# Will this change to a Trainium2 kernel pass its check?

The kernel runs 3 model parts in a row (gemma1b, dsv2, olmo1) on the 8 cores of one Trainium2 chip. It is written with Tile and Bass and kept as a source tree under src/, which a build step joins into one file. The check builds it, runs it in the instruction-level simulator with the race detector on, and compares the outputs with a reference. The source before the change passes.

## The change

~~~diff
--- a/src/olmo1/project.py
+++ b/src/olmo1/project.py
@@ -11,7 +11,7 @@
     k.pool.wait(k.pool.last)
     k.m["ones_f"] = k.pool.done(k.nc.gpsimd.memset(sb.tiny("ones_f", [128, 1], F32)[:], 1.0))
 def send(k):
-    k.m["y1T"] = k.exchange.gather(k.sb["y1T"][:], k.sb["y1b"][:, :, 0:48], "R p m t -> S p R m t", after=[k.m["y1b", 0, 1]])
+    k.m["y1T"] = k.exchange.gather(k.sb["y1T"][:], k.sb["y1b"][:, :, 0:48], "R p m t -> S p R m t", after=[k.m["y1b", 0, 1], k.m["xg", 1]])
 def center(k, bank):
     sb, y = k.sb, k.sb["y1T"][:].rearrange("p r m t -> p (r m) t")
     mean, t = column_sums(k, bank, [y[:, j, :] for j in range(16)], sb["over2048"][:], [k.m["y1T"], k.m["over2048"]])
--- a/src/phases/last.py
+++ b/src/phases/last.py
@@ -18,18 +18,19 @@
     for j in range(6):
         up(0, j)
     mlp.silu(k, 0)
+    mlp.product(k, 0)
+    up(1, 0)
+    down(0, 0, 1, 2, 3, banks=(5, 6, 7, 5))
     out.w_o(k, 1, 4)
-    mlp.product(k, 0)
     out.residual(k, 1, 4)
     project.prepare(k)
-    down(0, 0, 1, 2, 3, banks=(5, 6, 7, 5))
     out.send(k, 1, 4)
     k.m["kT free"] = [k.m["up done", 2], k.m["rows", "y0_0"], k.m["rows", "y0_1"]]
     inputs.load_keys(k, 0, k.m["query", 1, 1])
     for i in range(3):
         inputs.load_projection(k, i, k.m["down 1", 2])
     inputs.load_keys(k, 1, [k.m["kn", 1, 1], k.m["d_v", 1], k.m["d_out", 1]])
-    up(1, 0), up(1, 1)
+    up(1, 1)
     turn_keys(k, (4, 5), 0, 1)
     up(1, 2), up(1, 3)
     turn_keys(k, (4, 5), 2, 3)
@@ -39,7 +40,7 @@
     finish.turn_rows(k, 2, (4, 5))
     mlp.finish(k, 0, 6)
     project.send(k)
-    inputs.load_wo(k, k.m["y1b", 0, 1])
+    inputs.load_wo(k, [k.m["y1b", 0, 1], k.m["d_mix", 1].read])
     inputs.load_values(k, 2, k.m["y0 read"])
     inputs.load_values(k, 3, ())
     mlp.product(k, 1)
@@ -49,9 +50,9 @@
     out.end_scales(k, 1, 5)
     act_tables.use(k, "exp")
     up(2, 0)
-    project.center(k, 4)
     up(2, 1)
     turn_keys(k, (6, 7), 4, 5)
+    project.center(k, 4)
     for i in range(3):
         project.project(k, i, 5)
     project.token_scales(k, 4)
~~~

## Review

The diff reorders product, up, down, w_o and residual in src/phases/last.py and moves project.center. This look at the phase file asks what stands around its three hunks, which banks each step names, and which helpers the calls up, down and turn_keys go through.

~~~text
$ cat -n src/phases/last.py | sed -n '1,80p'
1	from src.common import act_tables
2	from src.common.warm import warm
3	from src.dsv2 import mlp, out, rows
4	from src.gemma1b import finish
5	from src.olmo1 import attend, inputs, project
6	from src.olmo1 import out as o_out
7	from src.phases.keys import turn_keys
8	from src.phases.mlp import UP
9	def dsv2_mlp_and_olmo1(k):
10	    up = lambda g, j: mlp.up_tile(k, g, j, UP[j % 2])
11	    def down(g, *quads, banks=(0, 1, 2, 3)):
12	        for n in quads:
13	            mlp.down(k, g, n // 2, n % 2, banks[n], n % 2 == 1)
14	    act_tables.use(k, "silu")
15	    out.start_scales(k, 0)
16	    warm(k, 5, 5)
17	    out.end_scales(k, 0, 5)
18	    for j in range(6):
19	        up(0, j)
20	    mlp.silu(k, 0)
21	    out.w_o(k, 1, 4)
22	    mlp.product(k, 0)
23	    out.residual(k, 1, 4)
24	    project.prepare(k)
25	    down(0, 0, 1, 2, 3, banks=(5, 6, 7, 5))
26	    out.send(k, 1, 4)
27	    k.m["kT free"] = [k.m["up done", 2], k.m["rows", "y0_0"], k.m["rows", "y0_1"]]
28	    inputs.load_keys(k, 0, k.m["query", 1, 1])
29	    for i in range(3):
30	        inputs.load_projection(k, i, k.m["down 1", 2])
31	    inputs.load_keys(k, 1, [k.m["kn", 1, 1], k.m["d_v", 1], k.m["d_out", 1]])
32	    up(1, 0), up(1, 1)
33	    turn_keys(k, (4, 5), 0, 1)
34	    up(1, 2), up(1, 3)
35	    turn_keys(k, (4, 5), 2, 3)
36	    inputs.load_keys(k, 2, k.m["keys read", 0])
37	    up(1, 4), up(1, 5)
38	    mlp.silu(k, 1)
39	    finish.turn_rows(k, 2, (4, 5))
40	    mlp.finish(k, 0, 6)
41	    project.send(k)
42	    inputs.load_wo(k, k.m["y1b", 0, 1])
43	    inputs.load_values(k, 2, k.m["y0 read"])
44	    inputs.load_values(k, 3, ())
45	    mlp.product(k, 1)
46	    out.start_scales(k, 1)
47	    down(1, 0, 1, 2, 3)
48	    finish.send_rows(k)
49	    out.end_scales(k, 1, 5)
50	    act_tables.use(k, "exp")
51	    up(2, 0)
52	    project.center(k, 4)
53	    up(2, 1)
54	    turn_keys(k, (6, 7), 4, 5)
55	    for i in range(3):
56	        project.project(k, i, 5)
57	    project.token_scales(k, 4)
58	    turn_keys(k, (6, 7), 6, 7)
59	    inputs.load_values(k, 1, k.m["keys read", 1])
60	    up(2, 2)
61	    project.rotate(k, 4, 5)
62	    mlp.finish(k, 1, 4)
63	    turn_keys(k, (6, 7), 8, 9, 10, 11)
64	    inputs.load_values(k, 0, k.m["keys read", 2])
65	    rows.rows(k, 0, 5)
66	    for name in ("y0_0", "y0_1", "y0_2", "y1_0"):
67	        k.finished.output(k.sp, name)
68	    attend.scores(k, 0, 96, 4)
69	    up(2, 3)
70	    attend.turn_scores(k, 4, 5, 6)
71	    attend.softmax(k, 5, 6)
72	    up(2, 4)
73	    up(2, 5)
74	    attend.turn_probs(k, 5, 6)
75	    act_tables.use(k, "silu")
76	    mlp.silu(k, 2)
77	    mlp.product(k, 2)
78	    attend.mix(k, 0, 96, 4)
79	    down(2, 0, 1, 2, 3)
80	    o_out.w_o(k, 4)
~~~

src/phases/last.py lines 9-80 show down(0) on banks 5, 6, 7, 5 at line 25, out.w_o and out.residual with bank 4 at lines 21 and 23, and helpers in src/dsv2/mlp.py and out.py. This look asks where the functions of the reordered calls, load_wo, and the tiles d_mix, y1b, y1T and xg are defined and used.

~~~text
$ grep -rnE 'd_mix|y1b|y1T|xg|^UP|load_wo|def (w_o|residual|send|down|up_tile|silu|product|gather)\b' src
src/olmo1/inputs.py:13:def load_wo(k, after):
src/olmo1/project.py:13:def send(k):
src/olmo1/project.py:14:    k.m["y1T"] = k.exchange.gather(k.sb["y1T"][:], k.sb["y1b"][:, :, 0:48], "R p m t -> S p R m t", after=[k.m["y1b", 0, 1]])
src/olmo1/project.py:16:    sb, y = k.sb, k.sb["y1T"][:].rearrange("p r m t -> p (r m) t")
src/olmo1/project.py:17:    mean, t = column_sums(k, bank, [y[:, j, :] for j in range(16)], sb["over2048"][:], [k.m["y1T"], k.m["over2048"]])
src/olmo1/project.py:18:    k.dve.wait(k.m["y1T"], t)
src/olmo1/plan.py:6:    at = row("C", 0, ("o_v0", [128, 64, 128], BF), ("y1T", [128, 8, 2, 48], BF), ("o_c", [128, 16, 48], BF), ("o_sq", [128, 16, 48], BF),
src/olmo1/out.py:3:def w_o(k, bank):
src/olmo1/out.py:11:    k.m["y2b"] = k.banks.free[bank] = tt(k.dve, y2[:], out, sb["y1b"][:, :, 0:48], ALU.add)
src/gemma1b/mlp.py:4:def up_tile(k, g, j, banks):
src/gemma1b/finish.py:21:def send(k, g, bank):
src/gemma1b/out.py:79:def send(k, g, after=()):
src/phases/last.py:11:    def down(g, *quads, banks=(0, 1, 2, 3)):
src/phases/last.py:42:    inputs.load_wo(k, k.m["y1b", 0, 1])
src/phases/mlp.py:5:UP = ((0, 2), (1, 3))
src/phases/attention.py:104:def residual(k):
src/phases/dsv2.py:27:        inputs.load_up(k, "up", 12, k.m["d_mix", 0])
src/phases/dsv2.py:29:        inputs.load_down(k, range(6), k.m["xg", 0])
src/common/exchange.py:25:    def gather(self, out, in_, word=None, after=()):
src/dsv2/mlp.py:6:    k.pe.wait(k.m["d_pad"], k.m[w], k.m["xg", h], k.banks.free[bank])
src/dsv2/mlp.py:8:        t = mm(k, k.banks.acc(bank, 128, n), k.sb[w][:, FF * kt + h0 : FF * kt + h0 + 128], k.sb[f"xg{h}"][:, kt // 2, 128 * (kt % 2) + c0 : 128 * (kt % 2) + c0 + n],
src/dsv2/mlp.py:19:def up_tile(k, g, j, banks):
src/dsv2/mlp.py:27:def silu(k, g, j0=0, j1=6):
src/dsv2/mlp.py:32:def product(k, g, j0=0, j1=6):
src/dsv2/mlp.py:37:def down(k, g, i, quad, bank, on_act):
src/dsv2/mlp.py:64:    e = k.banks.free[bank] = tt(k.dve, sb["y1b"][:, tile_, cols], y, sb["x2"][:, tile_, cols], ALU.add)
src/dsv2/mlp.py:66:        k.m["y1b", g, i] = e
src/dsv2/rows.py:4:    k.pe.wait([k.m["y1b", g, m] for g in ((0, 1), (2,))[tile] for m in tiles], k.banks.free[bank])
src/dsv2/rows.py:6:        t = turn(k, k.banks.turn(bank, 128, 128, 128 * (m - first)), sb["y1b"][:, m, cols], k.c["ident"], mark=True)
src/dsv2/plan.py:14:        ("d_t2", [128, 128], F32), ("d_cosT", [128, 256], BF), ("d_sinT", [128, 256], BF), ("d_mix_src", [128, 2, 128], BF),
src/dsv2/plan.py:20:        ("d_probT0", [128, 2, 128], BF), ("d_v", [128, 2, 256], BF), ("d_mix0", [128, 8, 2, 128], BF))
src/dsv2/plan.py:22:    row("D", 13312, ("d_mix1", [128, 8, 2, 128], BF))
src/dsv2/plan.py:23:    row("D", 17408, ("xg1", [128, 8, 258], BF), ("d_prob1", [128, 2, 256], F32))
src/dsv2/plan.py:24:    row("D", 27136, ("xg0", [128, 8, 258], BF), ("xg_src", [128, 2, 258], BF))
src/dsv2/plan.py:27:    row("D", 3584, ("y1_tok", [128, 2, 256], BF), *((f"d_hid{g}", [128, 6, n], BF) for g, (_, n) in enumerate(GROUPS)), ("y1b", [128, 2, 256], BF))
src/dsv2/attend.py:29:    k.act.wait(t, k.m["d_mix", 0].read if g else None)
src/dsv2/attend.py:30:    e = k.banks.free[bank] = act_copy(k, sb["d_mix_src"][:, h, :], out)
src/dsv2/attend.py:32:        k.m["d_mix", g] = k.exchange.gather(sb[f"d_mix{g}"][:], sb["d_mix_src"][:], "R p h t -> S p R h t", after=[e, k.m["y0b", 2] if g else None])
src/dsv2/out.py:8:def w_o(k, g, bank):
src/dsv2/out.py:10:    k.pe.wait(k.m["d_mix", g], k.m["loaded", "d_wo"], k.banks.free[bank])
(49 lines in all)
~~~

The calls out.w_o, out.residual and out.send come from src/dsv2/out.py by the import at src/phases/last.py line 3. This look asks which engines, banks, tiles and waits those three functions use.

~~~text
$ cat -n src/dsv2/out.py | sed -n '1,60p'
1	import concourse.bass as bass
2	from src.common.kit import ALU, F32, I32, X
3	from src.common.norms import over_tokens, squares
4	from src.common.ops import copy, mm, ts, tt
5	from src.dsv2.config import EPS, YT
6	def _cols(g):
7	    return slice(128 * g, 128 * g + 128)
8	def w_o(k, g, bank):
9	    sb = k.sb
10	    k.pe.wait(k.m["d_mix", g], k.m["loaded", "d_wo"], k.banks.free[bank])
11	    for m in (0, 1):
12	        for j in range(16):
13	            k.m["d_out", g] = mm(k, k.banks.acc(bank, 128, 128, 128 * m), sb["d_wo"][:, j, 128 * m : 128 * m + 128],
14	                                 sb[f"d_mix{g}"][:, j // 2, j % 2, :], j == 0, j == 15, mark=j == 15)
15	def residual(k, g, bank):
16	    sb, dve = k.sb, k.dve
17	    shape = lambda a: a.rearrange("p (r o t) -> p r o t", r=8, o=1)
18	    dve.wait(k.m["d_out", g], k.m["gains"])
19	    for m in (0, 1):
20	        x = sb[f"yr{g}"][:, :, bass.ds((k.dve_pid * 2 + m) % YT, 1), :]
21	        a = tt(dve, shape(sb["x2"][:, m, _cols(g)]), shape(k.banks.acc(bank, 128, 128, 128 * m)), x, ALU.add)
22	    k.banks.free[bank] = k.m["x2", g] = a
23	    dve.wait(a)
24	    e = tt(dve, sb["xg_src"][:, g, 0:256].rearrange("p (m t) -> p m t", m=2), sb["x2"][:, :, _cols(g)], over_tokens(k.g["d_m"], 128), ALU.mult)
25	    k.m["xg_src", g] = e
26	    k.m["x2_sq", g] = squares(k, sb["x2"][:, :, _cols(g)], a, sb["x2_sq"][:, :, _cols(g)])
27	def send(k, g, bank):
28	    sb = k.sb
29	    k.pe.wait(k.m["x2_sq", g], k.m["ones"], k.banks.free[bank])
30	    for m in (0, 1):
31	        t = mm(k, k.banks.acc(bank, 128, 1), sb["x2_sq"][:, m, _cols(g)], sb["ones"][:, 0:1], m == 0, m == 1, mark=m == 1)
32	    k.dve.wait(t)
33	    a = k.banks.free[bank] = copy(k.dve, sb["xg_src"].bitcast(F32)[:, g, 128:129], k.banks.acc(bank, 128, 1))
34	    before = [k.m["y0b", 2]] if g else []
35	    k.m["xg", g] = k.exchange.gather(sb[f"xg{g}"].bitcast(I32)[:], sb["xg_src"].bitcast(I32)[:, g, :], "R p c -> S p R c", after=[a, k.m["xg_src", g], *before])
36	def start_scales(k, g):
37	    sb = k.sb
38	    total, scale = sb.tiny(f"x2_total{g}", [128, 1], F32), sb.tiny(f"x2_scale{g}", [128, 1], F32)
39	    k.dve.wait(k.m["xg", g])
40	    parts = sb[f"xg{g}"].bitcast(F32)[:, :, 128:129].rearrange("p r c -> p c r")
41	    a = k.dve.done(k.nc.vector.tensor_reduce(out=total[:], in_=parts, axis=X, op=ALU.add))
42	    k.dve.wait(a)
43	    a = ts(k.dve, total[:], total[:], 1.0 / 2048, ALU.mult, EPS, ALU.add)
44	    k.pool.wait(a, k.pool.last)
45	    k.m["x2_scale", g] = tt(k.pool, scale[:], total[:], sb["minus_half"][:], ALU.pow)
46	def end_scales(k, g, bank):
47	    sb, scale = k.sb, k.sb[f"x2_scale{g}"]
48	    k.pe.wait(k.m["x2_scale", g], k.m["ident_f"], k.banks.free[bank])
49	    t = mm(k, k.banks.acc(bank, 128, 128), scale[:].to_broadcast([128, 128]), sb["ident_f"][:], True, True, mark=True)
50	    k.dve.wait(t)
51	    k.m["r2", g] = k.banks.free[bank] = copy(k.dve, sb["r2"][:, _cols(g)], k.banks.acc(bank, 128, 128))
~~~

src/dsv2/out.py lines 8-35 show w_o(1) waiting for d_mix 1, d_wo and the bank, and send(1) gathering xg1 into k.m xg 1. The diff puts up(1, 0) before that send, and src/dsv2/mlp.py line 6 waits on k.m xg h. Which halves h and which earlier names do the group 1 up tile, product, down and finish need?

~~~text
$ cat -n src/dsv2/mlp.py | sed -n '1,75p'
1	from src.common.kit import ACT, ALU
2	from src.common.ops import act_copy, activate, copy, mm, tt
3	from src.dsv2.config import FF, GROUPS, HIDDEN, half
4	def _product(k, g, j, w, bank):
5	    (_, n), (h, c0), h0 = GROUPS[g], half(g), HIDDEN[j][0]
6	    k.pe.wait(k.m["d_pad"], k.m[w], k.m["xg", h], k.banks.free[bank])
7	    for kt in range(16):
8	        t = mm(k, k.banks.acc(bank, 128, n), k.sb[w][:, FF * kt + h0 : FF * kt + h0 + 128], k.sb[f"xg{h}"][:, kt // 2, 128 * (kt % 2) + c0 : 128 * (kt % 2) + c0 + n],
9	               kt == 0, kt == 15, mark=kt == 15)
10	    return t
11	def zero_rows(k):
12	    for g in range(3):
13	        for rows in (slice(32, 64), slice(64, 128)):
14	            k.pool.wait(k.pool.last)
15	            k.m["d_zeros"] = k.pool.done(k.nc.gpsimd.memset(k.sb[f"d_hid{g}"][rows, 5, :], 0.0))
16	def _a(k, g):
17	    c0 = half(g)[1]
18	    return k.sb["d_a"][:, :, c0 : c0 + GROUPS[g][1]]
19	def up_tile(k, g, j, banks):
20	    sb, (c0, n), size = k.sb, GROUPS[g], HIDDEN[j][1]
21	    for w, bank, out in (("d_gate", banks[0], _a(k, g)), ("d_up", banks[1], sb[f"d_hid{g}"])):
22	        t = _product(k, g, j, w, bank)
23	        k.dve.wait(t, k.m["r2", half(g)[0]], k.m["d_hid", 1] if g == 2 else None, k.m["d_zeros"])
24	        k.m["d_ab", g] = k.banks.free[bank] = tt(k.dve, out[0:size, j, 0:n], k.banks.acc(bank, size, n), sb["r2"][0:size, c0 : c0 + n], ALU.mult)
25	def _parts(j0, j1):
26	    return [(slice(0, 128), slice(j0, min(j1, 5)))] * (j0 < 5) + [(slice(0, HIDDEN[-1][1]), slice(5, 6))] * (j1 == 6)
27	def silu(k, g, j0=0, j1=6):
28	    k.act.wait(k.m["d_ab", g])
29	    for rows, tiles in _parts(j0, j1):
30	        a = _a(k, g)[rows, tiles, :]
31	        k.m["d_silu", g] = activate(k, a, a, ACT.Silu)
32	def product(k, g, j0=0, j1=6):
33	    k.dve.wait(k.m["d_silu", g])
34	    for rows, tiles in _parts(j0, j1):
35	        hid = k.sb[f"d_hid{g}"][rows, tiles, :]
36	        k.m["d_hid", g] = tt(k.dve, hid, _a(k, g)[rows, tiles, :], hid, ALU.mult)
37	def down(k, g, i, quad, bank, on_act):
38	    sb, n, src = k.sb, GROUPS[g][1], k.sb[f"d_y_src{g}"]
39	    y = k.banks.acc(bank, 128, 4 * n).rearrange("p (s t) -> p s t", s=4)
40	    k.pe.wait(k.m["d_down"], k.m["d_hid", g], k.banks.free[bank])
41	    for s in range(4):
42	        m = 2 * (4 * quad + s) + i
43	        for j in range(6):
44	            t = mm(k, y[:, s, :], sb["d_down"][:, j, 128 * m : 128 * m + 128], sb[f"d_hid{g}"][:, j, :], j == 0, j == 5, mark=j == 5)
45	    lane = k.act if on_act else k.dve
46	    lane.wait(t)
47	    out = src[:, 4 * quad : 4 * quad + 4, i, :]
48	    e = k.banks.free[bank] = act_copy(k, out, y) if on_act else copy(k.dve, out, y)
49	    k.m["d_y part", g, i, quad] = e
50	    dst = sb[f"d_y_dst{g}"]
51	    if quad and g == 2:
52	        k.m["d_y", g, i] = k.exchange.scatter(dst[:, :, i, :], src[:, :, i, :], "R p S t -> S p R t", after=[k.m["d_y part", g, i, b] for b in (0, 1)])
53	    elif quad and i:
54	        parts = [k.m["d_y part", g, a, b] for a in (0, 1) for b in (0, 1)]
55	        k.m["d_y", g, 0] = k.m["d_y", g, 1] = k.exchange.scatter(dst[:], src[:], "R p S i t -> S p R i t", after=parts)
56	def finish(k, g, bank, tiles=(0, 1)):
57	    sb, (c0, n), count = k.sb, GROUPS[g], len(tiles)
58	    y, tile_ = k.banks.acc(bank, 128, count * n), slice(tiles[0], tiles[-1] + 1)
59	    k.pe.wait([k.m["d_y", g, i] for i in tiles], k.banks.free[bank])
60	    for r in range(8):
61	        t = mm(k, y, k.c["ident"], sb[f"d_y_dst{g}"][:, r, tile_, :], r == 0, r == 7, mark=r == 7)
62	    k.dve.wait(t)
63	    cols, y = slice(c0, c0 + n), y.rearrange("p (i t) -> p i t", i=count)
64	    e = k.banks.free[bank] = tt(k.dve, sb["y1b"][:, tile_, cols], y, sb["x2"][:, tile_, cols], ALU.add)
65	    for i in tiles:
66	        k.m["y1b", g, i] = e
~~~

src/dsv2/plan.py lines 20-27 place d_mix1, xg0, xg1, xg_src, d_hid and y1b in named rows, as the grep printed. Which byte ranges of region D do these tiles share, and what sizes do GROUPS have there?

~~~text
$ cat -n src/dsv2/plan.py | sed -n '1,45p'
1	from src.common.kit import BF, F32
2	from src.dsv2.config import FF, GROUPS, PAD
3	def place(k):
4	    row = k.sb.row
5	    row("C", 0, ("d_wq", [128, 9, 384], BF), ("d_wkv", [128, 9, 192], BF), ("d_lift", [128, 4, 512], BF), ("d_wo", [128, 16, 256], BF),
6	        ("d_down", [128, 6, 2048], BF))
7	    at = row("C", 24704, ("d_wq_raw", [128, 16, 384], BF), ("d_wkv_raw", [128, 16, 192], BF))
8	    assert at <= k.sb.at["d_down"] + 5 * 4096
9	    row("A", 0, ("d_gate", [128, 16 * FF + PAD], BF), ("d_up", [128, 16 * FF + PAD], BF))
10	    at = row("D", 43712, *((f"yr{h}", [128, 8, 11, 16], BF) for h in (0, 1)),
11	             *((f"kvT{h}", [128, 512], BF) for h in (0, 1)), *((f"kv_src{h}", [128, 64], BF) for h in (0, 1)),
12	             *((f"k_raw{h}", [128, 128], BF) for h in (0, 1)))
13	    at = row("D", at, ("qn", [128, 2, 256], BF), ("q_raw", [128, 256], BF), ("q_rot", [128, 256], BF), ("d_t1", [128, 128], F32),
14	        ("d_t2", [128, 128], F32), ("d_cosT", [128, 256], BF), ("d_sinT", [128, 256], BF), ("d_mix_src", [128, 2, 128], BF),
15	        ("k_rot", [128, 256], BF), ("kn", [128, 2, 256], BF), ("fold", [128, 384], F32))
16	    assert k.sb.at["fold"] == 58304 and at <= 60096
17	    row("D", 56768, ("fold2", [128, 384], F32))
18	    row("D", 60096, ("x2", [128, 2, 256], F32))
19	    row("D", 0, ("lat_sq0", [128, 4, 128], BF), ("lat_r0", [128, 128], F32), ("d_prob0", [128, 2, 128], F32), ("d_probn0", [128, 2, 128], BF),
20	        ("d_probT0", [128, 2, 128], BF), ("d_v", [128, 2, 256], BF), ("d_mix0", [128, 8, 2, 128], BF))
21	    row("D", 8704, ("lat_sq1", [128, 4, 128], BF), ("lat_r1", [128, 128], F32), ("d_probn1", [128, 2, 256], BF), ("d_probT1", [128, 2, 256], BF))
22	    row("D", 13312, ("d_mix1", [128, 8, 2, 128], BF))
23	    row("D", 17408, ("xg1", [128, 8, 258], BF), ("d_prob1", [128, 2, 256], F32))
24	    row("D", 27136, ("xg0", [128, 8, 258], BF), ("xg_src", [128, 2, 258], BF))
25	    row("D", 12288, ("x2_sq", [128, 2, 256], BF))
26	    row("D", 0, ("r2", [128, 256], F32), ("d_a", [128, 6, 128], BF))
27	    row("D", 3584, ("y1_tok", [128, 2, 256], BF), *((f"d_hid{g}", [128, 6, n], BF) for g, (_, n) in enumerate(GROUPS)), ("y1b", [128, 2, 256], BF))
28	    row("D", 8704, *((f"d_y_src{g}", [128, 8, 2, n], BF) for g, (_, n) in enumerate(GROUPS)))
29	    for g, place_ in enumerate((58560, 43712, 32768)):
30	        row("D", place_, (f"d_y_dst{g}", [128, 8, 2, GROUPS[g][1]], BF))
~~~

src/olmo1/plan.py line 6 places y1T directly after o_v0, in a row that starts at byte 0 of region C. Which lines place rows in that plan, and which other tiles share the bytes of y1T, o_wo and d_mix1?

~~~text
$ grep -rnE 'row\(|def row|at = |after\(' src
src/olmo1/plan.py:4:    row("B", 0, ("o_kT", [128, 96, 128], BF), ("o_w", [128, 3, 16, 256], BF))
src/olmo1/plan.py:5:    row("C", 0, ("o_keys", [128, 2, 32, 128], BF))
src/olmo1/plan.py:6:    at = row("C", 0, ("o_v0", [128, 64, 128], BF), ("y1T", [128, 8, 2, 48], BF), ("o_c", [128, 16, 48], BF), ("o_sq", [128, 16, 48], BF),
src/olmo1/plan.py:9:    row("D", 36864, ("o_v1", [128, 16, 128], BF))
src/olmo1/plan.py:10:    at = row("D", 46272, ("o_v2", [128, 16, 128], BF), ("o_wo", [128, 16, 256], BF))
src/olmo1/plan.py:12:    at = row("D", 40960, ("o_e", [96, 128], F32), ("o_p", [96, 128], BF), ("o_pT", [128, 96], BF), ("o_qk", [128, 4, 48], BF),
src/olmo1/plan.py:15:    row("D", 25600, ("o_cg", [128, 16, 48], BF))
src/olmo1/plan.py:16:    row("D", 31232, ("o_s", [128, 96], F32))
src/olmo1/out.py:12:def rows(k, bank):
src/gemma1b/inputs.py:20:def _by_row(k, name):
src/gemma1b/inputs.py:24:    batch.load(*_by_row(k, "w_k"))
src/gemma1b/inputs.py:27:    k.m[name] = k.stream.load(*_by_row(k, name), after)
src/gemma1b/plan.py:6:    row("A", 0, ("x_tok", [128, 3, 1152], BF), ("xT", [128, 9, 384], BF), ("w_k", [128, 9, 256], BF), ("w_v", [128, 9, 256], BF),
src/gemma1b/plan.py:9:    row("B", 0, ("w_gate", [128, KT * FF + PAD], BF), ("w_up", [128, KT * FF + PAD], BF), ("w_down", [128, 7, 1152], BF))
src/gemma1b/plan.py:10:    row("B", 0, *((f"y0_side{g}", [128, KT, 128], BF) for g in (0, 1)), *((f"y0_rows{g}", [128, 1152], BF) for g in (0, 1)))
src/gemma1b/plan.py:11:    row("C", 22656, ("junk", [128, 3, 1152], BF), ("x48", [48, 1152], BF))
src/gemma1b/plan.py:12:    at = row("D", 0, ("mask", [128, 2, 384], BF), ("cos", [128, 3, 128], BF), ("sin", [128, 3, 128], BF), ("head_gains", [1, 512], BF),
src/gemma1b/plan.py:17:    at = row("D", at, ("mixT", [128, 2, 192], BF), ("cos_q", [128, 2, 128], BF), ("sin_q", [128, 2, 128], BF))
src/gemma1b/plan.py:19:    at = row("D", 32768, ("xo", [128, KT, OWN], BF), ("x1", [128, KT, OWN], F32), ("nsq", [128, KT, OWN], BF), ("yg", [128, KT, OWN], F32))
src/gemma1b/plan.py:21:        at = row("D", at, (f"h_src{g}", [128, KT, EACH], BF), (f"yr_src{g}", [128, KT + 2, EACH], BF))
src/gemma1b/plan.py:22:    at = row("D", at, ("y0_tok", [16, 1152], BF))
src/gemma1b/plan.py:25:        row("D", BLOCK * g + 4096, (f"y_src{g}", [128, 8, KT, EACH], BF), (f"y_dst{g}", [128, 8, KT, EACH], BF))
src/gemma1b/plan.py:26:    row("D", BLOCK * 2, ("hT2", [128, 8, KT, EACH], BF), ("hid2", [128, 7, 128], BF), ("gate2", [128, 7, 128], BF))
src/gemma1b/plan.py:27:    at = row("D", 43712, *((f"hT{g}", [128, 8, KT, EACH], BF) for g in (0, 1)), *((f"hid{g}", [128, 7, 128], BF) for g in (0, 1)),
src/gemma1b/qkv.py:31:    n, at = _rows(what, i), i + 3 * (what == "q")
src/gemma1b/out.py:22:    flat = lambda name: sb[f"{name}{a}"][:].rearrange("p s m t -> p s (m t)")
src/common/arena.py:7:        self.nc, self.tensors, self.tiny_at = nc, {}, ZONES["CONST"][0]
src/common/arena.py:8:        self.at = {}
src/common/arena.py:24:        at, self.tiny_at = self.tiny_at, self.tiny_at + (size + 31) // 32 * 32
src/common/arena.py:27:    def row(self, zone, at, *items):
src/common/consts.py:11:        base, at = c // width * width, c % width
src/common/consts.py:60:    batch, at = Batch(k, k.pool, "consts2"), 0
src/common/consts.py:67:    batch, at = k.gains_batch
src/common/consts.py:74:    raw, at = k.sb["gains_raw"], 0
src/common/ops.py:27:def rowmax(k, out, a):
src/common/softmax.py:3:def row_softmax(k, name, parts, scale):
src/dsv2/rows.py:2:def rows(k, tile, bank, tiles=(0, 1)):
src/dsv2/plan.py:5:    row("C", 0, ("d_wq", [128, 9, 384], BF), ("d_wkv", [128, 9, 192], BF), ("d_lift", [128, 4, 512], BF), ("d_wo", [128, 16, 256], BF),
src/dsv2/plan.py:7:    at = row("C", 24704, ("d_wq_raw", [128, 16, 384], BF), ("d_wkv_raw", [128, 16, 192], BF))
src/dsv2/plan.py:9:    row("A", 0, ("d_gate", [128, 16 * FF + PAD], BF), ("d_up", [128, 16 * FF + PAD], BF))
(55 lines in all)
~~~

src/dsv2/plan.py shows fold from byte 58304 of D and d_y_dst0 from 58560, lat_sq1 and d_y_src0 both from 8704; src/dsv2/mlp.py lines 39-55 send d_y 0 without any wait on d_mix 1 of its own. How do gather and scatter order remote writes, semaphores and slots between cores, and what does .read mean?

~~~text
$ cat -n src/common/exchange.py | sed -n '1,75p'
1	from concourse import mybir
2	from src.common.lanes import Mark
3	F32 = mybir.dt.float32
4	class Exchange:
5	    def __init__(self, k):
6	        self.k, self.sends = k, 0
7	        self.all_read = []
8	    def _send(self, after, out, in_, **word):
9	        pool = self.k.pool
10	        pool.wait(after)
11	        n, self.sends = self.sends, self.sends + 1
12	        arrived, read = self.k.tc.alloc_semaphore(f"arrived{n}"), self.k.tc.alloc_semaphore(f"read{n}")
13	        trigger = pool.eng.remote_dma_broadcast_einops(out, in_, remote_sem=arrived, local_sem=read, **word)
14	        mark = Mark(arrived, trigger.ins.remote_sem_inc())
15	        mark.read = Mark(read, pool.eng.remote_dma_broadcast_local_sem_inc)
16	        mark.ready = after
17	        self.all_read.append(mark.read)
18	        return mark
19	    def prime(self):
20	        sb = self.k.sb
21	        if "prime_src" not in sb.tensors:
22	            self.k.m["prime_src"] = self.k.pool.done(self.k.nc.gpsimd.memset(sb.tiny("prime_src", [128, 2], F32)[:], 0.0))
23	        landing = sb.tiny(f"prime{self.sends}", [128, 8, 2], F32)
24	        self.all_read.append(self.gather(landing[:], sb["prime_src"][:], "R p c -> S p R c", after=[self.k.m["prime_src"]]))
25	    def gather(self, out, in_, word=None, after=()):
26	        return self._send(after, out, in_, repeat=word or "R p f -> S R p f")
27	    def scatter(self, out, in_, word, after=()):
28	        return self._send(after, out, in_, rearrange=word)
~~~

The plan lets fold, lat_sq1, lat_r1 and kn share bytes with d_y_dst0, d_y_src0 or o_wo. Which lines read or write these older tiles, who calls them for group 1, and which GROUPS values set the sizes?

~~~text
$ grep -rnE '"fold2?"|f"fold|lat_sq|lat_r|\bfold\b|^GROUPS|def half|"kn"|d_wo"|attend\.(mix|probs|turn|scores|softmax)|out\.(w_o|residual|send)\(|latent|keys\(k|query\(k' src
src/olmo1/inputs.py:5:def load_keys(k, chunk, after):
src/gemma1b/config.py:10:GROUPS, EACH = 3, 16
src/gemma1b/inputs.py:22:def load_keys(k):
src/gemma1b/tables.py:15:def build_keys(k, bank, part):
src/gemma1b/qkv.py:13:def keys(k, kt):
src/phases/last.py:21:    out.w_o(k, 1, 4)
src/phases/last.py:23:    out.residual(k, 1, 4)
src/phases/last.py:26:    out.send(k, 1, 4)
src/phases/last.py:28:    inputs.load_keys(k, 0, k.m["query", 1, 1])
src/phases/last.py:31:    inputs.load_keys(k, 1, [k.m["kn", 1, 1], k.m["d_v", 1], k.m["d_out", 1]])
src/phases/last.py:33:    turn_keys(k, (4, 5), 0, 1)
src/phases/last.py:35:    turn_keys(k, (4, 5), 2, 3)
src/phases/last.py:36:    inputs.load_keys(k, 2, k.m["keys read", 0])
src/phases/last.py:54:    turn_keys(k, (6, 7), 4, 5)
src/phases/last.py:58:    turn_keys(k, (6, 7), 6, 7)
src/phases/last.py:63:    turn_keys(k, (6, 7), 8, 9, 10, 11)
src/phases/last.py:68:    attend.scores(k, 0, 96, 4)
src/phases/last.py:70:    attend.turn_scores(k, 4, 5, 6)
src/phases/last.py:71:    attend.softmax(k, 5, 6)
src/phases/last.py:74:    attend.turn_probs(k, 5, 6)
src/phases/last.py:78:    attend.mix(k, 0, 96, 4)
src/phases/last.py:80:    o_out.w_o(k, 4)
src/phases/mlp.py:2:from src.dsv2 import fold
src/phases/mlp.py:18:        0: [lambda: attend.turn_probs(k, 1, 4), lambda: attend.mix(k, 1, 5)],
src/phases/mlp.py:20:        2: [lambda: fold.turn_tables(k, 4)],
src/phases/mlp.py:26:        7: [lambda: fold.fold_tile(k, "wkv", 0), lambda: fold.fold_tile(k, "wkv", 1)],
src/phases/mlp.py:27:        8: [lambda: fold.fold_tile(k, "wkv", 2), lambda: fold.fold_tile(k, "wkv", 3)],
src/phases/mlp.py:28:        9: [lambda: fold.fold_tile(k, "wkv", 4), lambda: fold.fold_lift(k, 0)],
src/phases/mlp.py:29:        10: [lambda: fold.fold_tile(k, "wkv", 5), lambda: fold.fold_lift(k, 1)],
src/phases/mlp.py:30:        11: [lambda: fold.fold_tile(k, "wkv", 6), lambda: fold.fold_lift(k, 2)],
src/phases/mlp.py:31:        12: [lambda: fold.fold_tile(k, "wkv", 7), lambda: fold.fold_lift(k, 3)],
src/phases/mlp.py:32:        13: [lambda: fold.fold_tile(k, "wkv", 8)],
src/phases/mlp.py:46:            fold.fold_tile(k, "wq", n - 3)
src/phases/mlp.py:50:    fold.fold_tile(k, "wq", 3)
src/phases/mlp.py:54:    fold.fold_tile(k, "wq", 4)
src/phases/mlp.py:57:    fold.fold_tile(k, "wq", 5)
src/phases/mlp.py:59:    fold.fold_tile(k, "wq", 6)
src/phases/mlp.py:63:        fold.fold_tile(k, "wq", j)
src/phases/attention.py:3:from src.dsv2 import fold
src/phases/attention.py:13:    inputs.load_keys(k)
(121 lines in all)
~~~

src/phases/dsv2.py lines 27-29 printed in the first grep load the up and down weights after d_mix 0 and xg 0. What stands on each engine between the group 1 attention and the phase of the diff, and in which order and banks?

~~~text
$ cat -n src/phases/dsv2.py | sed -n '1,70p'
1	from src.dsv2 import attend, inputs, lift, mlp, out, project
2	from src.gemma1b import finish
3	from src.gemma1b import mlp as g_mlp
4	from src.phases.mlp import gemma1b_down, late_end
5	def queries(k, g, banks):
6	    for part, bank in zip((2, 0, 1), banks):
7	        project.query_tile(k, g, part, bank)
8	    project.rotate_queries(k, g, banks[0])
9	def lift_half(k, g, banks):
10	    a, b, c, d = banks
11	    lift.latent_squares(k, g)
12	    lift.keys(k, g, 0, a)
13	    lift.keys(k, g, 1, b)
14	    lift.latent_scales(k, g, c)
15	    lift.values(k, g, d)
16	    lift.scale_keys(k, g, 0, a)
17	    lift.scale_keys(k, g, 1, b)
18	def stream_for_mlp(k, part):
19	    if part == 0:
20	        inputs.load_up(k, "gate", 0, [k.m["y", 0].ready, k.m["x1", 2], k.m["y_attn", 1]])
21	        inputs.load_up(k, "gate", 4, k.m["y", 1].ready)
22	        inputs.load_up(k, "gate", 8, k.m["yr", 1].ready)
23	    elif part == 1:
24	        inputs.load_tiles(k, "w_o", 0, 16, k.m["kvT", 0].ready)
25	        for name, k0 in (("gate", 12), ("up", 0), ("up", 4), ("up", 8)):
26	            inputs.load_up(k, name, k0)
27	        inputs.load_up(k, "up", 12, k.m["d_mix", 0])
28	    else:
29	        inputs.load_down(k, range(6), k.m["xg", 0])
30	def first_half(k):
31	    project.latents(k, 0, 4)
32	    late_end(k)
33	    project.rotate_keys(k, 0, 5)
34	    queries(k, 0, (5, 6, 7))
35	    g_mlp.late_product(k, 2)
36	    lift_half(k, 0, (4, 5, 2, 3))
37	    project.latents(k, 1, 0)
38	    attend.scores(k, 0, 0, 6)
39	    attend.scores(k, 0, 1, 7)
40	    attend.softmax(k, 0, (6, 7))
41	    project.rotate_keys(k, 1, 1)
42	    queries(k, 1, (5, 0, 1))
43	    attend.turn_probs(k, 0, 0, 2)
44	    attend.turn_probs(k, 0, 1, 3)
45	    attend.mix(k, 0, 0, 6)
46	    attend.mix(k, 0, 1, 7)
47	    finish.spread_rows(k, 0)
48	def second_half(k):
49	    gemma1b_down(k, 2)
50	    lift_half(k, 1, (4, 5, 0, 1))
51	    out.w_o(k, 0, 3)
52	    out.residual(k, 0, 3)
53	    attend.scores(k, 1, 0, 4)
54	    attend.scores(k, 1, 1, 5)
55	    out.send(k, 0, 2)
56	    mlp.zero_rows(k)
57	    finish.spread_rows(k, 1)
58	    attend.softmax(k, 1, (4, 5))
59	    finish.turn_all_rows(k, 0, (0, 1))
60	    finish.start(k, 2, 6)
61	    finish.end(k, 2, 7)
62	    attend.turn_probs(k, 1, 0, 2)
63	    attend.turn_probs(k, 1, 1, 3)
64	    attend.mix(k, 1, 0, 0)
65	    attend.mix(k, 1, 1, 1)
66	def dsv2_attention(k):
67	    stream_for_mlp(k, 0)
68	    first_half(k)
69	    stream_for_mlp(k, 1)
70	    second_half(k)
~~~

src/common/exchange.py lines 8-19 give each send its own two semaphores, .read is the sender's local completion. src/phases/dsv2.py lines 59-65 put finish.start and finish.end before the group 1 mix, and d_mix 1 also waits for y0b 2. Which gemma1b tiles still lie at 58560 of D, where a remote d_y_dst0 now lands without d_mix 1?

~~~text
$ cat -n src/gemma1b/plan.py | sed -n '1,45p'
1	from src.common.kit import BF, F32
2	from src.gemma1b.config import EACH, FF, GROUPS, KT, OWN, PAD
3	BLOCK = 8704
4	def place(k):
5	    row = k.sb.row
6	    row("A", 0, ("x_tok", [128, 3, 1152], BF), ("xT", [128, 9, 384], BF), ("w_k", [128, 9, 256], BF), ("w_v", [128, 9, 256], BF),
7	        ("w_q", [128, 9, 256], BF), ("w_o", [128, 2, 1152], BF),
8	        *((f"w_{way}{a}", [128, 8, 9, 16 - 8 * a], BF) for way in ("src", "dst") for a in (0, 1)))
9	    row("B", 0, ("w_gate", [128, KT * FF + PAD], BF), ("w_up", [128, KT * FF + PAD], BF), ("w_down", [128, 7, 1152], BF))
10	    row("B", 0, *((f"y0_side{g}", [128, KT, 128], BF) for g in (0, 1)), *((f"y0_rows{g}", [128, 1152], BF) for g in (0, 1)))
11	    row("C", 22656, ("junk", [128, 3, 1152], BF), ("x48", [48, 1152], BF))
12	    at = row("D", 0, ("mask", [128, 2, 384], BF), ("cos", [128, 3, 128], BF), ("sin", [128, 3, 128], BF), ("head_gains", [1, 512], BF),
13	             ("ck", [128, 3, 256], F32), ("sk", [128, 3, 256], F32), ("cq", [128, 2, 256], F32), ("sq", [128, 2, 256], F32),
14	             ("kT", [128, 2, 384], BF), ("qT", [128, 2, 192], BF), ("v", [128, 3, 256], BF), ("t1", [128, 2, 256], F32),
15	             ("t2", [128, 2, 256], F32), ("kr", [128, 2, 256], BF), ("prob", [128, 2, 384], F32), ("probn", [128, 2, 384], BF),
16	             ("probT", [128, 3, 192], BF))
17	    at = row("D", at, ("mixT", [128, 2, 192], BF), ("cos_q", [128, 2, 128], BF), ("sin_q", [128, 2, 128], BF))
18	    assert at <= 32768
19	    at = row("D", 32768, ("xo", [128, KT, OWN], BF), ("x1", [128, KT, OWN], F32), ("nsq", [128, KT, OWN], BF), ("yg", [128, KT, OWN], F32))
20	    for g in range(GROUPS):
21	        at = row("D", at, (f"h_src{g}", [128, KT, EACH], BF), (f"yr_src{g}", [128, KT + 2, EACH], BF))
22	    at = row("D", at, ("y0_tok", [16, 1152], BF))
23	    assert at <= 43712
24	    for g in range(GROUPS):
25	        row("D", BLOCK * g + 4096, (f"y_src{g}", [128, 8, KT, EACH], BF), (f"y_dst{g}", [128, 8, KT, EACH], BF))
26	    row("D", BLOCK * 2, ("hT2", [128, 8, KT, EACH], BF), ("hid2", [128, 7, 128], BF), ("gate2", [128, 7, 128], BF))
27	    at = row("D", 43712, *((f"hT{g}", [128, 8, KT, EACH], BF) for g in (0, 1)), *((f"hid{g}", [128, 7, 128], BF) for g in (0, 1)),
28	             ("act1", [128, 2, 128], BF))
29	    assert at <= 58304
~~~

src/gemma1b/plan.py lines 6-29 name no tile from 58560 on, with the row at 43712 asserted to end by 58304. Open are the newcomers of the next layer: which olmo1 tiles share C bytes 14464-22656 with d_wo, or D bytes near d_mix_src and d_y_dst0?

~~~text
$ cat -n src/olmo1/plan.py | sed -n '1,30p'
1	from src.common.kit import BF, F32
2	def place(k):
3	    row = k.sb.row
4	    row("B", 0, ("o_kT", [128, 96, 128], BF), ("o_w", [128, 3, 16, 256], BF))
5	    row("C", 0, ("o_keys", [128, 2, 32, 128], BF))
6	    at = row("C", 0, ("o_v0", [128, 64, 128], BF), ("y1T", [128, 8, 2, 48], BF), ("o_c", [128, 16, 48], BF), ("o_sq", [128, 16, 48], BF),
7	             ("o_mix", [128, 8, 2, 48], BF))
8	    assert at <= 22656
9	    row("D", 36864, ("o_v1", [128, 16, 128], BF))
10	    at = row("D", 46272, ("o_v2", [128, 16, 128], BF), ("o_wo", [128, 16, 256], BF))
11	    assert at == 58560
12	    at = row("D", 40960, ("o_e", [96, 128], F32), ("o_p", [96, 128], BF), ("o_pT", [128, 96], BF), ("o_qk", [128, 4, 48], BF),
13	             ("o_vT", [128, 96], F32), ("o_q", [128, 96], BF), ("o_qxk", [128, 96], F32))
14	    assert at <= 43712
15	    row("D", 25600, ("o_cg", [128, 16, 48], BF))
16	    row("D", 31232, ("o_s", [128, 96], F32))
~~~

The grep printed project.center taking column sums of y1T, with k.m y1T waited for on dve. Which engines does center write with, into o_c and o_sq, what does prepare set, and do project or token_scales need anything that turn_keys(4, 5) now precedes?

~~~text
$ cat -n src/olmo1/project.py | sed -n '1,60p'
1	from src.common.kit import ALU, BF, F32
2	from src.common.norms import column_sums, over_tiles, over_tokens, squares
3	from src.common.ops import copy, mm, rsqrt, stt, ts, tt
4	def prepare(k):
5	    sb, dve = k.sb, k.dve
6	    temp = sb.tiny("o_rot_t", [128, 128], F32)
7	    dve.wait(k.m["tables"], k.m["gains"])
8	    a = ts(dve, temp[:], k.c["ident"], k.g["cos"], ALU.mult)
9	    dve.wait(a)
10	    k.m["o_rot"] = stt(dve, sb.tiny("o_rot", [128, 128], BF)[:], k.c["swap128"], k.g["sin"], temp[:], ALU.mult, ALU.add)
11	    k.pool.wait(k.pool.last)
12	    k.m["ones_f"] = k.pool.done(k.nc.gpsimd.memset(sb.tiny("ones_f", [128, 1], F32)[:], 1.0))
13	def send(k):
14	    k.m["y1T"] = k.exchange.gather(k.sb["y1T"][:], k.sb["y1b"][:, :, 0:48], "R p m t -> S p R m t", after=[k.m["y1b", 0, 1]])
15	def center(k, bank):
16	    sb, y = k.sb, k.sb["y1T"][:].rearrange("p r m t -> p (r m) t")
17	    mean, t = column_sums(k, bank, [y[:, j, :] for j in range(16)], sb["over2048"][:], [k.m["y1T"], k.m["over2048"]])
18	    k.dve.wait(k.m["y1T"], t)
19	    k.m["o_c"] = k.banks.free[bank] = tt(k.dve, sb["o_c"][:], y, over_tiles(mean, 16), ALU.subtract)
20	    k.dve.wait(k.m["o_c"])
21	    k.m["o_cg"] = tt(k.dve, sb["o_cg"][:], sb["o_c"][:], over_tokens(k.g["o_a"], 48), ALU.mult)
22	    k.m["o_sq"] = squares(k, sb["o_c"][:], k.m["o_c"], sb["o_sq"][:])
23	def project(k, i, bank):
24	    out = k.banks.acc(bank, 128, 288).rearrange("p (t b) -> p t b", t=6)
25	    k.pe.wait(k.m["o_cg"], k.m["o_w", i], k.banks.free[bank] if i == 0 else None)
26	    for part in (2 * i, 2 * i + 1):
27	        for j in range(16):
28	            k.m["o_qkv"] = mm(k, out[:, part, :], k.sb["o_w"][:, i, j, 128 * (part % 2) : 128 * (part % 2) + 128], k.sb["o_cg"][:, j, :], j == 0, j == 15, mark=j == 15)
29	def token_scales(k, bank):
30	    sb = k.sb
31	    scale = sb.tiny("o_scale", [128, 48], F32)
32	    var, t = column_sums(k, bank, [sb["o_sq"][:, j, :] for j in range(16)], sb["over2048"][:], [k.m["o_sq"]])
33	    k.act.wait(t)
34	    k.m["o_scale"] = k.banks.free[bank] = rsqrt(k, scale[:], scale[:], var, 1.0, sb["eps"][:])
35	def rotate(k, bank, qkv_bank):
36	    sb, dve = k.sb, k.dve
37	    qkv = k.banks.acc(qkv_bank, 128, 288).rearrange("p (t b) -> p t b", t=6)
38	    dve.wait(k.m["o_qkv"], k.m["o_scale"], k.m["y0 read"])
39	    a = tt(dve, sb["o_qk"][:], qkv[:, 0:4, :], over_tiles(sb["o_scale"][:], 4), ALU.mult)
40	    k.m["o_vT"] = k.banks.free[qkv_bank] = tt(dve, sb["o_vT"][:].rearrange("p (h b) -> p h b", h=2), qkv[:, 4:6, :], over_tiles(sb["o_scale"][:], 2), ALU.mult)
41	    k.pe.wait(a, k.m["o_rot"], k.banks.free[bank])
42	    rot = k.banks.acc(bank, 128, 192)
43	    t = mm(k, rot, sb["o_rot"][:], sb["o_qk"][:].rearrange("p a b -> p (a b)"), True, True, mark=True)
44	    dve.wait(t)
45	    k.m["o_q"] = copy(dve, sb["o_q"][:], rot[:, 0:96])
46	    dve.wait(k.m["o_q"])
47	    k.m["o_qxk"] = k.banks.free[bank] = tt(dve, sb["o_qxk"][:], sb["o_q"][:], rot[:, 96:192], ALU.mult)
~~~

The olmo1 plan puts y1T over d_wo (row from C 0, 16384 in) and o_wo over d_mix_src, both now guarded by an added wait; project.center reads y1T and writes o_c, o_cg and o_sq, needed by later calls. Those lines show no tile that turn_keys lacks. Unread remain the body of turn_keys, the columns in GROUPS and the wait merging of the lanes. Does the changed kernel pass?

## Verdict

1. The change puts product(0), up(1, 0) and down(0) before out.w_o(1), so a core's d_y 0 scatter no longer implies its d_out 1, and y1b 0 no longer implies d_out 1 on the other cores. It also moves project.center.
2. y1T over d_wo: y1T starts at C 16384 (o_v0 is 64*128*2 bytes); d_wo spans 14464 to 22656. y1b formerly followed w_o(1) through the down matmuls. Now project.send waits for xg 1, whose sends follow residual(1) and d_out 1 on each core (out.py 18-35).
3. o_wo over d_mix_src: o_wo spans D 50368 to 58560, d_mix_src 56256 to 56768. The added d_mix 1 .read orders the load after the sender's reads.
4. d_y_dst0 starts at 58560, above o_wo. Of the plans read, the tile fold (58304 to 59840) overlaps it; its use is likely in the earlier fold phase, before xg 0. Its readers were not opened.
5. d_y_src0 from 8704 overlaps lat_sq1 and lat_r1, whose group 1 use precedes the group 1 scores in src/phases/dsv2.py; down(0) follows on the PE. Likely closed; lift.py was not read.
6. Queue order: d_mix 1 is sent before this phase, xg 1 before project.send, so no cycle appears. Banks carry banks.free.
7. center still precedes project and token_scales, which need o_cg and o_sq. The step of most weight, 2, comes out ordered.

Forecast: passes.

## The check

~~~text
tile_stack_gemma1b_dsv2_olmo1.py: 47 modules, 1876 lines
Relative error of output 0 in the simulator: 5.175e-03
Relative error of output 1 in the simulator: 6.809e-03
Relative error of output 2 in the simulator: 7.753e-03
1 passed
~~~

## What the pass rests on

The changed kernel passed, with relative errors of 5.175e-03, 6.809e-03 and 7.753e-03 for the three outputs. This patch removes the wait for xg 1 before the y1T gather, as that tile lies within d_wo on every core. Does the race detector then find the remote write of y1T unordered with the d_wo reads of w_o(1)?

The wait for xg 1 guards d_wo on the other cores. The gather writes y1T at C 16384 to 17920, inside d_wo at 14464 to 22656. With down(0) now before out.w_o(1), a core's d_y 0 scatter no longer proves that its w_o(1) has read d_wo; arrival of xg 1 does, since each core sends it after residual(1). Without the wait, y1T sent by one core can land while another core's matmuls of w_o(1) are still reading, so the race detector should report a RaceCondition.

~~~diff
--- a/src/olmo1/project.py
+++ b/src/olmo1/project.py
@@ -11,7 +11,7 @@
     k.pool.wait(k.pool.last)
     k.m["ones_f"] = k.pool.done(k.nc.gpsimd.memset(sb.tiny("ones_f", [128, 1], F32)[:], 1.0))
 def send(k):
-    k.m["y1T"] = k.exchange.gather(k.sb["y1T"][:], k.sb["y1b"][:, :, 0:48], "R p m t -> S p R m t", after=[k.m["y1b", 0, 1], k.m["xg", 1]])
+    k.m["y1T"] = k.exchange.gather(k.sb["y1T"][:], k.sb["y1b"][:, :, 0:48], "R p m t -> S p R m t", after=[k.m["y1b", 0, 1]])
 def center(k, bank):
     sb, y = k.sb, k.sb["y1T"][:].rearrange("p r m t -> p (r m) t")
     mean, t = column_sums(k, bank, [y[:, j, :] for j in range(16)], sb["over2048"][:], [k.m["y1T"], k.m["over2048"]])
~~~

The build succeeds and the run fails with a data race: RaceCondition between the remote DMA write of y1T and a PE matmul read of d_wo in out.w_o, src/dsv2/out.py line 13.

~~~text
tile_stack_gemma1b_dsv2_olmo1.py: 47 modules, 1876 lines
E   concourse.bass_interp.WorkerRaceCondition: Worker process crashed during simulation: 3 (exit code 1), 4 (exit code 1), 5 (exit code 1), 6 (exit code 1), 7 (exit code 1), 8 (exit code 1)
E   Worker 3 raised bass_rust.RaceCondition: Multi-core race on timed_kernel/y1T_222: prior op issued by core 2, current op issued by core 0 (detected on core 2)
E   WRITE(timed_kernel/y1T_222) without proper synchronization with prior op READ(timed_kernel/d_wo_161) which is core 2 PE instruction #1460, but this WRITE is only synchronized with core 2 PE instructions through #1455.
E   Prior Instruction I-2879 :  PE Matmult out=[dt.float32@bank4_set:[[512, 128], [1, 128]]] in=[dt.bfloat16@timed_kernel/d_mix1_199_set+512:[[2048, 128], [1, 128]], dt.bfloat16@timed_kernel/d_wo_161_set+1024:[[4096, 128], [1, 128]]] start_tensor_calc=False stop_tensor_calc=False tile_size=(128, 128) tile_position=(0, 0)  layer=timed_kernel
E   Current Instruction I-3214 :  PL RemoteDMABroadcastHostgenTriggerAnt wait:S[lane_dve]>=241 out=[dt.bfloat16@timed_kernel/y1T_222_set:[[768, 128], [1, 768]]] in=[dt.bfloat16@timed_kernel/y1b_211_set:[[512, 128], [256, 2], [1, 48]]] contiguous_bytes=96 remote_sem=172 remote_sem_name=arrived18 local_sem_update=SyncUpdate(sync_type='semaphore', id=173, ant_name='read18', update_mode='sem-add-imm', update_value=16, update_reg=None) src_stride_d=0 src_stride_i=262144 src_stride_j=512 dst_stride_s=192 dst_stride_i=262144 dst_stride_j=96 dim_i=128 dim_j=2 dst_shared=False cce=0 cce_dtype=0 replica_group_size=8 port_peer_only=False  layer=timed_kernel
E   Prior READ AP: PhysicalAccessPattern(ap=[[4096, 128], [1, 128]], offset=1024, dtype=dt.bfloat16, dynamic_ap_info=None, memref='timed_kernel/d_wo_161', memsetref='timed_kernel/d_wo_161_set', shape_register=None, bass_ap=None)
E   Current WRITE AP: PhysicalAccessPattern(ap=[[768, 128], [48, 2], [1, 48]], offset=0, dtype=dt.bfloat16, dynamic_ap_info=None, memref='timed_kernel/y1T_222', memsetref='timed_kernel/y1T_222_set', shape_register=None, bass_ap=None)
E   Shadow view of prior READ:1254
E   Shadow view of current WRITE:1884
E   Prior Instruction Traceback:
E     File "test_sim_stack_gemma1b_dsv2_olmo1.py", line 1161, in test_tile_stack_gemma1b_dsv2_olmo1
E       _rtest()
E     File "test_sim_stack_gemma1b_dsv2_olmo1.py", line 867, in test_tile_stack_gemma1b_dsv2_olmo1
E       _ret = tile_stack_gemma1b_dsv2_olmo1_kernel(tc, ins, outs)
E     File "src/main.py:29, in tile_stack_gemma1b_dsv2_olmo1_kernel
E       schedule__run(k)
E     File "src/schedule.py:7, in schedule__run
E       phases_last__dsv2_mlp_and_olmo1(k)
E     File "src/phases/last.py:24, in phases_last__dsv2_mlp_and_olmo1
E       dsv2_out__w_o(k, 1, 4)
E     File "src/dsv2/out.py:13, in dsv2_out__w_o
E       k.m["d_out", g] = common_ops__mm(k, k.banks.acc(bank, 128, 128, 128 * m), sb["d_wo"][:, j, 128 * m : 128 * m + 128],
E     File "src/common/ops.py:3, in common_ops__mm
E       inst = k.nc.tensor.matmul(out, lhsT=lhsT, rhs=rhs, start=start, stop=stop)
E   Current Instruction Traceback:
E     File "test_sim_stack_gemma1b_dsv2_olmo1.py", line 1161, in test_tile_stack_gemma1b_dsv2_olmo1
E       _rtest()
E     File "test_sim_stack_gemma1b_dsv2_olmo1.py", line 867, in test_tile_stack_gemma1b_dsv2_olmo1
E       _ret = tile_stack_gemma1b_dsv2_olmo1_kernel(tc, ins, outs)
E     File "src/main.py:29, in tile_stack_gemma1b_dsv2_olmo1_kernel
E       schedule__run(k)
E     File "src/schedule.py:7, in schedule__run
E       phases_last__dsv2_mlp_and_olmo1(k)
E     File "src/phases/last.py:42, in phases_last__dsv2_mlp_and_olmo1
E       olmo1_project__send(k)
E     File "src/olmo1/project.py:14, in olmo1_project__send
E       k.m["y1T"] = k.exchange.gather(k.sb["y1T"][:], k.sb["y1b"][:, :, 0:48], "R p m t -> S p R m t", after=[k.m["y1b", 0, 1]])
E     File "src/common/exchange.py:26, in gather
E       return self._send(after, out, in_, repeat=word or "R p f -> S R p f")
E     File "src/common/exchange.py:13, in _send
E       trigger = pool.eng.remote_dma_broadcast_einops(out, in_, remote_sem=arrived, local_sem=read, **word)
E     File "concourse/bass.py", line 830, in remote_dma_broadcast_einops
E   (The other workers' errors are in this exception's `raised`, and on stderr.)
1 failed
~~~

## Why

The change passes with k.m["xg", 1] among the waits of the y1T gather in src/olmo1/project.py. In region C, y1T (16384 to 17920) lies inside d_wo (14464 to 22656). With down(0) ahead of out.w_o(1), y1b 0 no longer shows that the other cores' w_o(1) matmuls have read d_wo; the arrival of xg 1, which each core sends after residual(1), does. Removing that wait alone gave a RaceCondition: core 0's y1T write against core 2's PE read of d_wo at src/dsv2/out.py line 13. The runs do not isolate the .read wait on load_wo, the moved project.center, or the overlap of d_y_dst0 with fold. In these runs, writing y1T over d_wo held where the gather's waits implied that every core's w_o(1) was finished, and failed where they did not imply another core's.

Read before the verdict: src/phases/last.py:1-80, src/dsv2/out.py:1-60, src/dsv2/mlp.py:1-75, src/dsv2/plan.py:1-45, src/common/exchange.py:1-75, src/phases/dsv2.py:1-70, src/gemma1b/plan.py:1-45, src/olmo1/plan.py:1-30, src/olmo1/project.py:1-60.
